# Will this change to a Trainium2 kernel pass its check?

The kernel runs 3 model parts in a row (tinyllama, hgrn, minicpm2) on the 8 cores of one Trainium2 chip. It is written with Tile and Bass and kept as a source tree under src/, which a build step joins into one file. The check builds it, runs it in the instruction-level simulator with the race detector on, and compares the outputs with a reference. The source before the change passes.

## The change

~~~diff
--- a/src/schedule.py
+++ b/src/schedule.py
@@ -33,36 +33,46 @@
 def prompt(cx, t, h, m):
     three = range(3)
     projects, attends, outputs, x1s, ins, outs, t.ends = ([f(cx, t, i) for i in three] for f in (t_project.project, t_attend.attend, t_output.output, t_output.finish, t_in.ffn_in, t_out.ffn_out, t_out.finish))
+    entries = [t_entry.entry(cx, t, i) for i in three]
+    cx.stream.advance()
+    t_weights.rotary(cx, t.p)
     t.vectors.clear()
-    cx.stream.advance()
     cx.consts.identity(t.gains.load, cx.consts.load_masks)
     cx.exchange.open()
     t.own.load()
     t_weights.own_columns(cx, t.p)
     t.gains.turn()
-    t_entry.entry(cx, t, 0)
+    run(entries[0])
     x, here = cx.stream.get("x0")
     warm(cx, 8, x[:, 0:512], here)
     cx.stream.free("x0", *t.x_read[0], cx.pe.now())
     cx.consts.shape_mask()
     t_weights.shape_rotary(cx, t.p)
-    step(projects[0])
-    t_entry.entry(cx, t, 1)
+    step(projects[0], projects[0])
+    keep_warm(cx, 7)
     run(projects[0])
-    step(attends[0], projects[1], attends[0])
-    t_entry.entry(cx, t, 2)
+    keep_warm(cx, 2)
+    step(attends[0])
+    step(entries[1])
+    step(attends[0])
+    keep_warm(cx, 2)
+    step(projects[1])
+    step(attends[0])
+    run(entries[1])
     cx.stream.free("x1", *t.x_read[1])
+    run(attends[0])
+    step(projects[1])
+    step(entries[2])
+    run(outputs[0], projects[1], entries[2])
     cx.stream.free("x2", *t.x_read[2])
-    run(projects[1], attends[0])
-    step(attends[1])
-    run(outputs[0])
-    step(projects[2], attends[1])
-    run(projects[2], attends[1])
+    step(projects[2], attends[1], projects[2], attends[1], attends[1])
+    run(projects[2])
     step(attends[2])
-    run(outputs[1])
+    run(attends[1], outputs[1])
     t.own.turn()
     step(attends[2], attends[2])
-    run(x1s[0], attends[2], outputs[2])
+    run(attends[2])
+    run(x1s[0], outputs[2])
     t_in.join_columns(cx, t)
     weave(ins[0], x1s[1], pause(5), x1s[2])
     t.vectors.load(t.vectors.cleared)
@@ -77,6 +87,9 @@
     run(outs[1])
     weave(outs[2], pause(1), t.ends[0])
     run(t.ends[1])
+def keep_warm(cx, count):
+    w, here = cx.stream.get("w_q")
+    warm(cx, count, w[:, 0:2, :].rearrange("p k n -> p (k n)"), here)
 def recurrence(cx, t, h):
     three = range(3)
     h.glu_done, h.trail_free = t.glu_done, [t.down[2]]
--- a/src/states.py
+++ b/src/states.py
@@ -30,8 +30,7 @@
     return t, h, m
 def order_of_loads(cx, t, h, ti, hi, mi):
     gate = lambda marks, i: Gate(lambda: marks.get(i))
-    x_qkv, wo_up, down = (lambda v: (v[:4], v[4:-3], v[-3:]))(t_weights.loads(cx, ti))
+    first, down = (lambda v: (v[:-3], v[-3:]))(t_weights.loads(cx, ti))
     hgrn, minicpm2 = h_weights.loads(hi), m_weights.loads(mi)
-    rotary = lambda: t_weights.rotary(cx, t.p)
-    return [*x_qkv, rotary, *wo_up, gate(t.x1all, 1), *down, *hgrn[:-1], gate(h.x1all, 0), hgrn[-1], *minicpm2]
+    return [*first, gate(t.x1all, 1), *down, *hgrn[:-1], gate(h.x1all, 0), hgrn[-1], *minicpm2]
 
--- a/src/tinyllama/attend.py
+++ b/src/tinyllama/attend.py
@@ -4,7 +4,11 @@
 PAIRS = ((0, 1), (2, 3))
 def attend(cx, s, i):
     nc, p, n = cx.nc, s.p, T * (i + 1)
-    ready = _softmax(cx, s, i, n)
+    weighed = _weigh(cx, s, i, n)
+    yield
+    ready = {}
+    for heads, rs, sm, end in weighed:
+        ready.update(zip(heads, normalize(cx, [p.p[:, h, 0:n] for h in heads], rs, sm, end)))
     yield
     turned = [_turned(cx, s, i, n, pair, [ready[h] for h in pair]) for pair in PAIRS]
     yield
@@ -19,11 +23,11 @@
     cx.arena.wide.give(out, end)
     s.attended[i] = m
     s.mixT[i] = end
-def _softmax(cx, s, i, n):
+def _weigh(cx, s, i, n):
     nc, p = cx.nc, s.p
     groups = ((0, 2), (1, 3)) if 2 * n <= 512 else ((0,), (1,), (2,), (3,))
     cols = p.soft_cols[:, 12 * i : 12 * i + 12]
-    ready, at = {}, 0
+    topped, weighed, at = [], [], 0
     for heads in groups:
         bank, free = cx.arena.wide.take()
         cx.hold(nc.tensor, *free, s.qkT[i], cx.consts.mask_ready)
@@ -35,12 +39,13 @@
             inst = nc.tensor.matmul(f[:, j, :], q, k, start=False, stop=True, skip_group_check=True)
         m = cx.pe.tick(inst)
         nm, sm, rs = (cols[:, 4 * c + at : 4 * c + at + len(heads)] for c in range(3))
-        top = tops(cx, f, nm, m)
+        topped.append((bank, heads, f, nm, sm, rs, tops(cx, f, nm, m)))
+        at += len(heads)
+    for bank, heads, f, nm, sm, rs, top in topped:
         end = exps(cx, [p.p[:, h, 0:n] for h in heads], f, nm, sm, top, *(s.p_read.get(h) for h in heads))
         cx.arena.wide.give(bank, end)
-        ready.update(zip(heads, normalize(cx, [p.p[:, h, 0:n] for h in heads], rs, sm, end)))
-        at += len(heads)
-    return ready
+        weighed.append((heads, rs, sm, end))
+    return weighed
 def _turned(cx, s, i, n, pair, ready):
     nc, p = cx.nc, s.p
     bank, free = cx.arena.small.take()
--- a/src/tinyllama/entry.py
+++ b/src/tinyllama/entry.py
@@ -15,6 +15,7 @@
         end = cx.dve.tick(nc.vector.tensor_tensor(p.hT[i][:, k0 : k0 + 8, :], bank.h.rearrange("p (k t) -> p k t", t=128), gain, ALU.mult))
         cx.arena.small.give(bank, end)
         s.hT[i].append(end)
+    yield
     ss, mean, r = (p.cols[:, 3 * i + j : 3 * i + j + 1] for j in range(3))
     squared = squares(cx, p.wide_junk[:], x[:], ss, here)
     s.r[i] = inverse_root(cx, r, mean, ss, D, squared)
--- a/src/tinyllama/project.py
+++ b/src/tinyllama/project.py
@@ -14,6 +14,8 @@
         lo += width
         if i == 2:
             cx.stream.free(n, m)
+        if n == "w_q":
+            yield
     s.projected[i] = m
     heads = bank.f[:, 0 : QUERY + E].rearrange("p (h e) -> p h e", e=E)
     read, end = rotate(cx, rot[:, 0:5, :], heads, p.cos[:, i, :], p.sin[:, i, :], r, p.first[:], p.second[:], m, s.r[i], p.ready, s.turned.get(i - 2))
--- a/src/tinyllama/weights.py
+++ b/src/tinyllama/weights.py
@@ -46,7 +46,7 @@
 def rotary(cx, p):
     ins, sem = cx.inputs("tinyllama"), cx.tc.alloc_semaphore("tinyllama_rotary")
     for j, n in enumerate(("cos", "sin")):
-        cx.nc.sync.dma_start(out=p.cs[:, :, j, :], in_=ins[n].rearrange("(i p) e -> p i e", p=128)).then_inc(sem, 16)
+        cx.nc.gpsimd.dma_start(out=p.cs[:, :, j, :], in_=ins[n].rearrange("(i p) e -> p i e", p=128)).then_inc(sem, 16)
     p.cs_in = Mark(sem, 32)
 def shape_rotary(cx, p):
     dve = cx.nc.vector
~~~

## Review

The change reorders the prompt phase, splits softmax into two loops and moves the rotary load to the gpsimd queue. What does the load order in states.py hand to the stream?

~~~text
$ cat -n src/states.py | sed -n '1,60p'
1	from types import SimpleNamespace
2	from src.common.consts import Consts
3	from src.common.stream import Gate, Stream
4	from src.common.vectors import Vectors, own_rows
5	from src.hgrn import plan as h_plan, weights as h_weights
6	from src.minicpm2 import plan as m_plan, weights as m_weights
7	from src.tinyllama import plan as t_plan, weights as t_weights
8	def states(cx):
9	    t, h, m = SimpleNamespace(), SimpleNamespace(), SimpleNamespace()
10	    ti, hi, mi = cx.inputs("tinyllama"), cx.inputs("hgrn"), cx.inputs("minicpm2")
11	    cx.consts = Consts(cx)
12	    names, pieces = own_rows(h_weights.vectors(hi) + m_weights.vectors(mi))
13	    t.vectors = h.vectors = m.vectors = Vectors(cx, "late", names, pieces, cx.nc.gpsimd)
14	    t.own = Vectors(cx, "own_g", ["g", "g+"], t_weights.own_pieces(cx, ti), cx.nc.gpsimd)
15	    t.gains = Vectors(cx, "gains", range(16), t_weights.gain_pieces(ti), cx.nc.scalar, step=4)
16	    t.mixed, t.x1all, t.y0T, h.mixed, h.x1all, h.parts = {}, {}, {}, {}, {}, {}
17	    cx.stream = Stream(cx, order_of_loads(cx, t, h, ti, hi, mi))
18	    t.p = t_plan.plan(cx)
19	    h.p = h_plan.plan(cx, t.p)
20	    m.p = m_plan.plan(cx, h.p)
21	    for s, names in (
22	        (t, "x_read r hT projected turned v qkT p_read pT_read attended mixT x1 x1_turned hid parts down y0 rows"),
23	        (h, "prepared s x1 x1_turned hid y1"),
24	    ):
25	        for n in names.split():
26	            setattr(s, n, {})
27	    t.glu_done, t.next = None, h.p
28	    h.y0T, h.y0, h.trailed, h.done, h.gate_free = t.y0T, t.y0, [None, None], [None, None], [None, None]
29	    m.keys, h.rows = {}, []
30	    return t, h, m
31	def order_of_loads(cx, t, h, ti, hi, mi):
32	    gate = lambda marks, i: Gate(lambda: marks.get(i))
33	    x_qkv, wo_up, down = (lambda v: (v[:4], v[4:-3], v[-3:]))(t_weights.loads(cx, ti))
34	    hgrn, minicpm2 = h_weights.loads(hi), m_weights.loads(mi)
35	    rotary = lambda: t_weights.rotary(cx, t.p)
36	    return [*x_qkv, rotary, *wo_up, gate(t.x1all, 1), *down, *hgrn[:-1], gate(h.x1all, 0), hgrn[-1], *minicpm2]
~~~

The change adds a second yield to the project generator after w_q. How many gaps does project.py have before the change, and does it hold a bank across them?

~~~text
$ cat -n src/tinyllama/project.py | sed -n '1,60p'
1	from src.common.pipes import chain, turn
2	from src.common.rope import rotate
3	from src.common.types import ACT
4	from src.tinyllama.config import E, KEYS, QKV, QUERY, SCORE_SCALE, T
5	def project(cx, s, i):
6	    nc, p = cx.nc, s.p
7	    hT, r, rot = p.hT[i], p.cols[:, 3 * i + 2 : 3 * i + 3], p.rot[i % 2]
8	    bank, free = cx.arena.wide.take()
9	    lo, waits = 0, {0: [*free, s.hT[i][0]], 8: [s.hT[i][1]]}
10	    for n, width in (("w_q", QUERY), ("w_k", KEYS), ("w_v", KEYS)):
11	        w, here = cx.stream.get(n)
12	        waits[0].append(here)
13	        m = cx.pe.tick(chain(cx, bank.f[:, lo : lo + width], [(hT[:, k, :], w[:, k, :]) for k in range(16)], waits))
14	        lo += width
15	        if i == 2:
16	            cx.stream.free(n, m)
17	    s.projected[i] = m
18	    heads = bank.f[:, 0 : QUERY + E].rearrange("p (h e) -> p h e", e=E)
19	    read, end = rotate(cx, rot[:, 0:5, :], heads, p.cos[:, i, :], p.sin[:, i, :], r, p.first[:], p.second[:], m, s.r[i], p.ready, s.turned.get(i - 2))
20	    cx.hold(nc.vector, end)
21	    end = cx.dve.tick(nc.vector.tensor_copy(rot[:, 5, :], rot[:, 4, :]))
22	    cx.hold(nc.scalar, read)
23	    s.v[i] = cx.act.tick(nc.scalar.activation(p.v[:, i, :], bank.f[:, QUERY + E : QKV], ACT.Copy, scale=r))
24	    cx.arena.wide.give(bank, s.v[i])
25	    yield
26	    flat = rot[:].rearrange("p h e -> p (h e)")
27	    bank, m = turn(cx, [(lambda h, b=b: h[:, T * b : T * b + T], flat[:, 128 * b : 128 * b + 128]) for b in range(3)], end)
28	    s.turned[i] = m
29	    t = slice(T * i, T * i + T)
30	    blocks = bank.h[:, 0:384].rearrange("p (b t) -> p b t", t=T)
31	    cx.hold(nc.scalar, m)
32	    cx.act.tick(nc.scalar.activation(p.qkT[:, 0:2, t], blocks[:, 0:2, :], ACT.Copy, scale=SCORE_SCALE))
33	    s.qkT[i] = cx.act.tick(nc.scalar.activation(p.qkT[:, 2, t], blocks[:, 2, :], ACT.Copy))
34	    cx.arena.small.give(bank, s.qkT[i])
~~~

The change splits the softmax of attend.py into two loops over the wide banks. Which banks, marks and gaps does the old attend hold?

~~~text
$ cat -n src/tinyllama/attend.py | sed -n '1,80p'
1	from src.common.softmax import exps, normalize, tops
2	from src.common.types import ACT
3	from src.tinyllama.config import HEADS, T
4	PAIRS = ((0, 1), (2, 3))
5	def attend(cx, s, i):
6	    nc, p, n = cx.nc, s.p, T * (i + 1)
7	    ready = _softmax(cx, s, i, n)
8	    yield
9	    turned = [_turned(cx, s, i, n, pair, [ready[h] for h in pair]) for pair in PAIRS]
10	    yield
11	    out, free = cx.arena.wide.take()
12	    cx.hold(nc.tensor, *free, *s.v.values())
13	    for pair, mark in zip(PAIRS, turned):
14	        m = _mix(cx, s, i, pair, out, mark)
15	        if pair is PAIRS[0]:
16	            yield
17	    cx.hold(nc.vector, m)
18	    end = cx.dve.tick(nc.vector.tensor_copy(p.mixT[i][:], out.f[:, 0:256]))
19	    cx.arena.wide.give(out, end)
20	    s.attended[i] = m
21	    s.mixT[i] = end
22	def _softmax(cx, s, i, n):
23	    nc, p = cx.nc, s.p
24	    groups = ((0, 2), (1, 3)) if 2 * n <= 512 else ((0,), (1,), (2,), (3,))
25	    cols = p.soft_cols[:, 12 * i : 12 * i + 12]
26	    ready, at = {}, 0
27	    for heads in groups:
28	        bank, free = cx.arena.wide.take()
29	        cx.hold(nc.tensor, *free, s.qkT[i], cx.consts.mask_ready)
30	        f = bank.f[:, 0 : n * len(heads)].rearrange("p (h n) -> p h n", n=n)
31	        nc.tensor.matmul(f[:, :, n - T : n], cx.consts.eye[:], cx.consts.mask[:].unsqueeze(1).to_broadcast([128, len(heads), T]), start=True, stop=False, skip_group_check=True)
32	        for j, h in enumerate(heads):
33	            lo = 64 * (h % 2)
34	            q, k = p.qkT[lo : lo + 64, h // 2, n - T : n], p.qkT[lo : lo + 64, 2, 0:n]
35	            inst = nc.tensor.matmul(f[:, j, :], q, k, start=False, stop=True, skip_group_check=True)
36	        m = cx.pe.tick(inst)
37	        nm, sm, rs = (cols[:, 4 * c + at : 4 * c + at + len(heads)] for c in range(3))
38	        top = tops(cx, f, nm, m)
39	        end = exps(cx, [p.p[:, h, 0:n] for h in heads], f, nm, sm, top, *(s.p_read.get(h) for h in heads))
40	        cx.arena.wide.give(bank, end)
41	        ready.update(zip(heads, normalize(cx, [p.p[:, h, 0:n] for h in heads], rs, sm, end)))
42	        at += len(heads)
43	    return ready
44	def _turned(cx, s, i, n, pair, ready):
45	    nc, p = cx.nc, s.p
46	    bank, free = cx.arena.small.take()
47	    cx.hold(nc.tensor, *free, *ready)
48	    for j, h in enumerate(pair):
49	        for b in range(i + 1):
50	            at = n * j + T * b
51	            inst = nc.tensor.transpose(bank.h[:, at : at + T], p.p[:, h, T * b : T * b + T], cx.consts.eye[:])
52	    m = cx.pe.tick(inst)
53	    s.p_read.update({h: m for h in pair})
54	    cx.hold(nc.scalar, m, *(s.pT_read.get(h) for h in pair))
55	    out = p.pT[:, pair[0] : pair[1] + 1, 0:n]
56	    end = cx.act.tick(nc.scalar.activation(out, bank.h[:, 0 : 2 * n].rearrange("p (h n) -> p h n", n=n), ACT.Copy))
57	    cx.arena.small.give(bank, end)
58	    return end
59	def _mix(cx, s, i, pair, out, turned):
60	    nc, p = cx.nc, s.p
61	    cx.hold(nc.tensor, turned)
62	    for b in range(i + 1):
63	        for h in pair:
64	            lo, c = 64 * (h % 2), T * (h // 2)
65	            inst = nc.tensor.matmul(out.f[lo : lo + 64, c : c + T], p.v[:, b, :], p.pT[:, h, T * b : T * b + T], start=b == 0, stop=b == i)
66	    m = cx.pe.tick(inst)
67	    s.pT_read.update({h: m for h in pair})
68	    return m
~~~

The change turns entry into a generator with one gap. What does entry.py take, free and record on each side of that gap?

~~~text
$ cat -n src/tinyllama/entry.py | sed -n '1,40p'
1	from src.common.norm import inverse_root, squares
2	from src.common.pipes import turn
3	from src.common.types import ALU
4	from src.tinyllama.config import D, STEP
5	def entry(cx, s, i):
6	    nc, p = cx.nc, s.p
7	    x, here = cx.stream.get(f"x{i}")
8	    s.hT[i] = []
9	    for half in range(2):
10	        k0 = 8 * half
11	        cols = [512 * (k // STEP) + k % STEP for k in range(k0, k0 + 8)]
12	        bank, m = turn(cx, [(lambda h, k=k: h[:, 128 * k : 128 * k + 128], x[:, c : c + 512 - STEP + 1 : STEP]) for k, c in enumerate(cols)], here)
13	        gain = s.gains.cols[:, k0 : k0 + 8].unsqueeze(2).to_broadcast([128, 8, 128])
14	        cx.hold(nc.vector, m, s.gains.ready)
15	        end = cx.dve.tick(nc.vector.tensor_tensor(p.hT[i][:, k0 : k0 + 8, :], bank.h.rearrange("p (k t) -> p k t", t=128), gain, ALU.mult))
16	        cx.arena.small.give(bank, end)
17	        s.hT[i].append(end)
18	    ss, mean, r = (p.cols[:, 3 * i + j : 3 * i + j + 1] for j in range(3))
19	    squared = squares(cx, p.wide_junk[:], x[:], ss, here)
20	    s.r[i] = inverse_root(cx, r, mean, ss, D, squared)
21	    s.x_read[i] = m, squared
~~~

The two softmax loops may now hold several banks at once. Which lines of src define the arena, and take and give from its wide and small pools?

~~~text
$ grep -rnE 'arena|class .*(Arena|Banks|Pool)|def (take|give)' src
src/minicpm2/output.py:9:    bank, free = cx.arena.wide.take()
src/minicpm2/output.py:15:    cx.arena.wide.give(bank, s.x1)
src/minicpm2/values.py:17:    cx.arena.small.give(bank, end)
src/minicpm2/values.py:18:    out, free = cx.arena.wide.take()
src/minicpm2/values.py:33:    cx.arena.wide.give(out, end)
src/minicpm2/project.py:16:    bank, free = cx.arena.wide.take()
src/minicpm2/project.py:22:    cx.arena.wide.give(bank, s.v)
src/minicpm2/project.py:31:    cx.arena.small.give(bank, s.operands)
src/minicpm2/plan.py:5:    tile, arena = cx.arena.tile, cx.arena
src/minicpm2/plan.py:14:    arena.reuse("early", 13312)
src/minicpm2/plan.py:22:    arena.reuse("work", 6144)
src/minicpm2/ffn.py:16:        bank, free = cx.arena.wide.take()
src/minicpm2/ffn.py:23:        cx.arena.wide.give(b, read, end)
src/minicpm2/ffn.py:27:    cx.arena.small.give(bank, end)
src/minicpm2/ffn.py:32:    bank, free = cx.arena.wide.take()
src/minicpm2/ffn.py:38:    cx.arena.wide.give(bank, end)
src/minicpm2/cache.py:18:        cx.arena.small.give(bank, s.keys[i])
src/minicpm2/scores.py:13:        bank, free = cx.arena.wide.take()
src/minicpm2/scores.py:32:        cx.arena.wide.give(bank, end)
src/minicpm2/entry.py:8:    (rows, free_rows), (cols, free_cols) = cx.arena.wide.take(), cx.arena.small.take()
src/minicpm2/entry.py:19:    cx.arena.small.give(cols, end)
src/minicpm2/entry.py:22:    cx.arena.wide.give(rows, s.res)
src/common/norm.py:21:    bank, free = cx.arena.small.take()
src/common/norm.py:26:    cx.arena.small.give(bank, end)
src/common/reduce.py:10:        bank, free = cx.arena.wide.take()
src/common/reduce.py:23:        cx.arena.wide.give(bank, end)
src/common/reduce.py:29:    bank, free = cx.arena.wide.take()
src/common/arena.py:13:    def __init__(self, arena, tensor):
src/common/arena.py:14:        self.arena, self.tensor, self.name, self.shape = arena, tensor, tensor.name, tensor.shape
src/common/arena.py:16:        self.arena.touched[self.name] = self
src/common/arena.py:24:    def take(self):
src/common/arena.py:26:    def give(self, bank, *marks):
src/common/arena.py:28:class Arena:
src/common/arena.py:33:        self.slab = stack.enter_context(nc.sbuf_tensor("arena", [128, pad + sum(AREAS.values())], U8))
src/common/stream.py:25:        size = cx.arena.end["ring"] - cx.arena.start["ring"]
src/common/stream.py:38:            x.tile = cx.arena.tile("ring", x.name, x.shape, at=lo)
src/common/consts.py:7:        tile = cx.arena.tile
src/common/vectors.py:7:        self.stage = cx.arena.tile("const", name + "_rows", [self.rows, 128 * step])
src/common/vectors.py:8:        self.cols = cx.arena.tile("const", name + "_cols", [128, len(names)], F32)
src/common/vectors.py:21:        bank, free = cx.arena.small.take()
(81 lines in all)
~~~

attend.py lines 24 to 42 take and give one wide bank per group; the changed code takes each group's bank before giving one, four at n = 384, and projects[2] holds one across attends[1]. The hazards are wide banks shared or missing, and reused rot, p, pT or scratch losing a wait. How many wide and small banks does the arena give, and in what order?

~~~text
$ cat -n src/common/arena.py | sed -n '1,80p'
1	from src.common.types import BF16, F32, U8
2	AREAS = {
3	    "const": 7040,
4	    "ring": 121600,
5	    "early": 20128,
6	    "flow": 10368,
7	    "mix": 12288,
8	    "entry": 12416,
9	    "parts": 12288,
10	    "work": 16512,
11	}
12	class Placed:
13	    def __init__(self, arena, tensor):
14	        self.arena, self.tensor, self.name, self.shape = arena, tensor, tensor.name, tensor.shape
15	    def __getitem__(self, key):
16	        self.arena.touched[self.name] = self
17	        return self.tensor[key]
18	class Bank(Placed):
19	    f = property(lambda self: self[:])
20	    h = property(lambda self: self[:].bitcast(BF16))
21	class Ring:
22	    def __init__(self, banks):
23	        self.left = [(b, ()) for b in banks]
24	    def take(self):
25	        return self.left.pop(0)
26	    def give(self, bank, *marks):
27	        self.left.append((bank, marks))
28	class Arena:
29	    def __init__(self, nc, stack):
30	        self.nc, self.touched = nc, {}
31	        pad = -nc.sbuf_base % 32
32	        base = nc.sbuf_base + pad
33	        self.slab = stack.enter_context(nc.sbuf_tensor("arena", [128, pad + sum(AREAS.values())], U8))
34	        self.start, self.end, self.used = {}, {}, {}
35	        for name, size in AREAS.items():
36	            self.start[name], self.end[name], self.used[name] = base, base + size, base
37	            base += size
38	        self.banks = [Bank(self, stack.enter_context(nc.psum_tensor(f"bank{i}", [128, 512], F32))) for i in range(8)]
39	        self.small, self.wide = Ring(self.banks[0:2]), Ring(self.banks[2:8])
40	    def tile(self, area, name, shape, dtype=BF16, at=None):
41	        size = (4 if dtype == F32 else 2) * _product(shape[1:])
42	        offset = self.used[area] if at is None else self.start[area] + at
43	        assert offset + size <= self.end[area], f"{name}: {size} bytes at {offset - self.start[area]} of area {area}"
44	        if at is None:
45	            self.used[area] = -(-(offset + size) // 32) * 32
46	        return Placed(self, self.nc.alloc_sbuf_tensor_at(name, list(shape), dtype, offset=offset))
47	    def reuse(self, area, at=0):
48	        self.used[area] = self.start[area] + at
49	def _product(xs):
50	    n = 1
51	    for x in xs:
52	        n *= x
53	    return n
~~~

entries[1] and entries[2] now run squares and inverse_root after other stages. Which engines and scratch tiles do these norm helpers use?

~~~text
$ cat -n src/common/norm.py | sed -n '1,50p'
1	from src.common.types import ACT, ALU, AX, EPS, F32
2	def squares(cx, junk, x, out, *after):
3	    cx.hold(cx.nc.scalar, cx.squared, *after)
4	    cx.squared = cx.act.tick(cx.nc.scalar.activation(junk, x, ACT.Square, accum_out=out))
5	    return cx.squared
6	def inverse_root(cx, out, mean, ss, width, *after):
7	    nc, n = cx.nc, out.shape[0]
8	    cx.hold(nc.vector, *after)
9	    m = cx.dve.tick(nc.vector.tensor_scalar(mean, ss, 1.0 / width, EPS, ALU.mult, ALU.add))
10	    cx.hold_pool(m, cx.consts.ready)
11	    return cx.pool.tick(nc.gpsimd.tensor_tensor(out, mean, cx.consts.minus_half[0:n], ALU.pow))
12	def gathered_root(cx, cols, every, slots, width, n, *after):
13	    nc = cx.nc
14	    pitch = every.shape[2] // 2
15	    parts = every[0:n].rearrange("p c f -> p (c f)").bitcast(F32).rearrange("p (c f) -> p f c", f=pitch)[:, pitch - 1, 0:slots]
16	    cx.hold(nc.vector, *after)
17	    m = cx.dve.tick(nc.vector.tensor_reduce(cols[:, 0:1], parts, AX.X, ALU.add))
18	    return inverse_root(cx, cols[:, 2:3], cols[:, 1:2], cols[:, 0:1], width, m)
19	def row(cx, out, scale, *after):
20	    nc = cx.nc
21	    bank, free = cx.arena.small.take()
22	    cx.hold(nc.tensor, *free, cx.consts.ready, *after)
23	    m = cx.pe.tick(nc.tensor.matmul(bank.f[:, 0:128], scale.to_broadcast([128, 128]), cx.consts.eye32[:], start=True, stop=True))
24	    cx.hold(nc.scalar, m)
25	    end = cx.act.tick(nc.scalar.activation(out, bank.f[:, 0:128], ACT.Copy))
26	    cx.arena.small.give(bank, end)
27	    return end
~~~

The reordered stages share tiles of one plan. Which TinyLlama tiles are placed where, and which of them share bytes?

~~~text
$ cat -n src/tinyllama/plan.py | sed -n '1,70p'
1	from types import SimpleNamespace
2	from src.common.types import F32
3	def plan(cx):
4	    tile, three = cx.arena.tile, range(3)
5	    p = SimpleNamespace()
6	    p.cs = tile("const", "cs", [128, 3, 2, 32])
7	    p.cos, p.sin = tile("const", "cosf", [128, 3, 64], F32), tile("const", "sinf", [128, 3, 64], F32)
8	    p.cols = tile("const", "cols", [128, 16], F32)
9	    p.soft_cols = tile("const", "soft_cols", [128, 36], F32)
10	    p.junk = tile("early", "junk", [128, 256], F32)
11	    p.hT = [tile("early", f"hT{i}", [128, 16, 128]) for i in three]
12	    p.qkT = tile("early", "qkT", [128, 3, 384])
13	    p.v = tile("early", "v", [128, 3, 64])
14	    p.first, p.second = (tile("early", n, [128, 5, 64], F32) for n in ("first", "second"))
15	    p.rot = [tile("early", f"rot{i}", [128, 6, 64]) for i in range(2)]
16	    cx.arena.reuse("early", 1024)
17	    p.glu = [tile("early", f"glu{i}", [128, 512], F32) for i in three]
18	    p.row = [tile("early", f"row{i}", [128, 128], F32) for i in three]
19	    cx.arena.reuse("early", 13312)
20	    p.hid = [tile("early", f"hid{i}", [128, 768]) for i in three]
21	    p.y0m = [tile("early", f"y0m{i}", [128, 258]) for i in three]
22	    p.mixT = [tile("flow", f"mixT{i}", [128, 256]) for i in three]
23	    p.x1 = tile("flow", "x1", [128, 3, 256], F32)
24	    p.x1m = [tile("flow", f"x1m{i}", [128, 258]) for i in three]
25	    p.y0 = [tile("flow", f"y0_{i}", [128, 256]) for i in three]
26	    p.xb = [tile("flow", f"xb{i}", [128, 256]) for i in range(2)]
27	    p.xown = tile("flow", "xown", [128, 3, 256])
28	    p.mixed = [tile("mix", f"mixed{i}", [128, 8, 256]) for i in three]
29	    p.x1all = [tile("entry", f"x1all{i}", [128, 8, 258]) for i in three]
30	    p.parts = [tile("parts", f"parts{i}", [128, 8, 256]) for i in three]
31	    p.wide_junk = tile("entry", "wide_junk", [128, 2048], at=0)
32	    p.stage = [tile("work", f"stage{i}", [128, 8, 256]) for i in range(2)]
33	    p.stage.append(tile("work", "stage2", [128, 8, 256], at=8192))
34	    p.p = tile("work", "p", [128, 4, 384])
35	    p.pT = tile("work", "pT", [128, 4, 384])
36	    return p
~~~

arena.py line 39 gives six wide banks, so four at once fit. plan.py lines 31 to 35 place wide_junk on the start of area entry, under x1all0, and stage2 at 8192, under p and pT. entries[2] now runs its squares after outputs[0]. What do output and finish wait on, and who writes x1all and stage2?

~~~text
$ cat -n src/tinyllama/output.py | sed -n '1,70p'
1	from src.common.norm import squares
2	from src.common.pipes import turn_out
3	from src.common.reduce import add_parts, groups_of, send_partial
4	from src.common.types import ALU, F32
5	from src.tinyllama.config import NEXT, REST, T
6	def output(cx, s, i):
7	    p = s.p
8	    w, here = cx.stream.get("wo")
9	    lhs = [p.mixT[i][:, 128 * k : 128 * k + 128] for k in range(2)]
10	    s.mixed[i] = yield from send_partial(cx, f"mix{i}", p.stage[i % 2], p.mixed[i], groups_of(NEXT, REST), lhs, [w[:, k, :] for k in range(2)], here, s.mixT[i], *cx.exchange.ends(f"mix{i - 2}"))
11	    if i == 2:
12	        cx.stream.free("wo", cx.pe.now())
13	def finish(cx, s, i):
14	    nc, p = cx.nc, s.p
15	    bank, m = add_parts(cx, p.mixed[i], slice(0, T), s.mixed[i])
16	    cx.hold(nc.vector, m, p.xown_in, s.x1_turned.get(i - 2))
17	    xb = p.xb[i % 2]
18	    b = cx.dve.tick(nc.vector.tensor_tensor(xb[:], bank.f[:, 0:256], p.xown[:, i, :], ALU.add))
19	    s.x1[i] = cx.dve.tick(nc.vector.tensor_tensor(p.x1[:, i, :], bank.f[:, 0:256], p.xown[:, i, :], ALU.add))
20	    cx.arena.wide.give(bank, s.x1[i])
21	    yield
22	    end = turn_out(cx, xb, 256, p.x1m[i], s.own.cols[:], b, s.own.ready)
23	    s.x1_turned[i] = cx.pe.now()
24	    stat = squares(cx, p.junk[:], p.x1[:, i, :], p.x1m[i][:].bitcast(F32)[:, 128:129], s.x1[i])
25	    s.x1all[i] = cx.exchange.gather(f"x1{i}", p.x1all[i][:], p.x1m[i][:], end, stat)
~~~

Where does the exchange class live and which lines open it, send, and wait for arrivals?

~~~text
$ grep -rnE 'wide_junk|x1all|exchange|def (send|open|scatter|gather|arrived|finish|hold_pool|remote)' src
src/states.py:16:    t.mixed, t.x1all, t.y0T, h.mixed, h.x1all, h.parts = {}, {}, {}, {}, {}, {}
src/states.py:36:    return [*x_qkv, rotary, *wo_up, gate(t.x1all, 1), *down, *hgrn[:-1], gate(h.x1all, 0), hgrn[-1], *minicpm2]
src/minicpm2/output.py:18:    s.x1all = cx.exchange.gather("x13", p.xall[1][:], p.xm[1][:], end, stat)
src/minicpm2/values.py:34:    s.mixall = cx.exchange.gather("mix3", p.mixall[:], p.mix[:].rearrange("p g i c -> p (g i c)"), end)
src/minicpm2/ffn.py:12:    joined = join_halves(cx, x[:], N, N, s.x1all)
src/minicpm2/ffn.py:13:    r = gathered_root(cx, p.cols[0:N, 0:3], x[:], 8, D, N, s.x1all)
src/minicpm2/ffn.py:17:        m = cx.pe.tick(chain(cx, bank.f[0:N, 0:FF], [(t, w[:, k, FF * h : FF * h + FF]) for k, t in enumerate(operand(x))], {0: [*free, here, s.x1all], 8: [joined]}))
src/minicpm2/ffn.py:28:    s.hall = cx.exchange.gather("hid3", p.hall[:], p.hT[:], end)
src/minicpm2/ffn.py:39:    s.y2all = cx.exchange.gather("y2", p.y2all[:], p.y2[:], end)
src/minicpm2/entry.py:24:    s.xall = cx.exchange.gather("x3", p.xall[0][:], p.xm[0][:], end, stat)
src/schedule.py:30:            cx.exchange.finish()
src/schedule.py:39:    cx.exchange.open()
src/schedule.py:85:    part = cx.exchange.ends("part")
src/schedule.py:87:    h.msg_free, h.flow_free = cx.exchange.ends("y0"), [t.y0[2]]
src/schedule.py:94:    out = lambda i, slot, *before: h_out.ffn_out(cx, h, i, slot, *cx.exchange.ends(*before))
src/schedule.py:95:    weave(ins[0], h_output.output(cx, h, 2, 0, *cx.exchange.ends("s0")), pause(4), h.x1s[1])
src/schedule.py:123:    h_out.send_rows(cx, h, (2,), m.mixall, m.x1all)
src/schedule.py:127:def arrived(cx, tiles, marks):
src/common/norm.py:12:def gathered_root(cx, cols, every, slots, width, n, *after):
src/common/reduce.py:7:def send_partial(cx, name, stage, every, groups, lhs, weights, *after):
src/common/reduce.py:26:    return cx.exchange.scatter(name, every[:], stage[:].rearrange("p c n -> p (c n)"), *ends)
src/common/exchange.py:11:    def gather(self, name, every, mine, *after):
src/common/exchange.py:13:    def scatter(self, name, every, mine, *after):
src/common/exchange.py:38:    def open(self):
src/common/exchange.py:44:    def finish(self):
src/common/context.py:3:from src.common.exchange import Exchange
src/common/context.py:12:        self.exchange = Exchange(self)
src/common/context.py:30:    def hold_pool(self, *marks):
src/tinyllama/ffn_out.py:13:    s.parts[i] = yield from send_partial(cx, f"part{i}", p.stage[slot], p.parts[i], groups_of(NEXT, REST), hid, rows, *here, s.hid[i], s.attended[2], *cx.exchange.ends("mix"))
src/tinyllama/ffn_out.py:18:def finish(cx, s, i):
src/tinyllama/ffn_out.py:28:    s.y0T[i] = cx.exchange.gather(f"y0t{i}", s.next.y0T[i][:], p.y0m[i][:], out, stat)
src/tinyllama/ffn_out.py:29:def send_rows(cx, s):
src/tinyllama/ffn_out.py:34:    s.rows = [cx.exchange.to_first("rows", pairs, *s.y0.values())]
src/tinyllama/output.py:10:    s.mixed[i] = yield from send_partial(cx, f"mix{i}", p.stage[i % 2], p.mixed[i], groups_of(NEXT, REST), lhs, [w[:, k, :] for k in range(2)], here, s.mixT[i], *cx.exchange.ends(f"mix{i - 2}"))
src/tinyllama/output.py:13:def finish(cx, s, i):
src/tinyllama/output.py:25:    s.x1all[i] = cx.exchange.gather(f"x1{i}", p.x1all[i][:], p.x1m[i][:], end, stat)
src/tinyllama/plan.py:29:    p.x1all = [tile("entry", f"x1all{i}", [128, 8, 258]) for i in three]
src/tinyllama/plan.py:31:    p.wide_junk = tile("entry", "wide_junk", [128, 2048], at=0)
src/tinyllama/ffn_in.py:20:    x, arrived = p.x1all[i], s.x1all[i]
src/tinyllama/entry.py:19:    squared = squares(cx, p.wide_junk[:], x[:], ss, here)
(47 lines in all)
~~~

output.py line 10 shows stage[i % 2], so outputs[2] uses stage 0, and stage2 at 8192 is left to ffn_out.py line 13 with s.attended[2]. finish gathers x1all0 at line 25, into the bytes of wide_junk. What orders a remote write of x1all0 after a local squares on wide_junk in the exchange?

~~~text
$ cat -n src/common/exchange.py | sed -n '1,80p'
1	from functools import reduce
2	from operator import and_
3	from concourse.replica_groups import get_cc_xor_peer_info
4	from src.common.order import Mark
5	from src.common.types import F32, I32
6	NODE = 128
7	class Exchange:
8	    ARRIVALS = 16
9	    def __init__(self, cx):
10	        self.cx, self.sent = cx, []
11	    def gather(self, name, every, mine, *after):
12	        return self._send(name, every, mine, after, repeat="R p f -> S p R f")
13	    def scatter(self, name, every, mine, *after):
14	        return self._send(name, every, mine, after, rearrange="R p (S f) -> S p R f")
15	    def _send(self, name, every, mine, after, **pattern):
16	        cx, pool = self.cx, self.cx.nc.gpsimd
17	        arrived, done = (cx.tc.alloc_semaphore(f"{name}_{end}") for end in ("in", "out"))
18	        cx.hold(pool, *after)
19	        pool.remote_dma_broadcast_einops(every.bitcast(I32), mine.bitcast(I32), remote_sem=arrived, local_sem=done, **pattern)
20	        end = Mark(done, pool.remote_dma_broadcast_local_sem_inc)
21	        self.sent.append((name, end))
22	        return Mark(arrived, self.ARRIVALS)
23	    def to_first(self, name, tiles, *after):
24	        cx, pool = self.cx, self.cx.nc.gpsimd
25	        arrived, done = (cx.tc.alloc_semaphore(f"{name}_{end}") for end in ("in", "out"))
26	        cx.hold(pool, *after)
27	        for arm in pool.switch_core_id(n=NODE):
28	            routes = [get_cc_xor_peer_info(arm.logical - arm.logical % 8 + r, r) for r in range(8)]
29	            mask = reduce(and_, (x.peer_dma_mask for x in routes))
30	            each, mine = len(tiles) * mask.bit_count(), routes[arm.logical % 8]
31	            for every, own in tiles:
32	                lo, n = arm.logical % 8 * own.shape[1], own.shape[1]
33	                pool.remote_dma(every[:, lo : lo + n], own, remote_sem=arrived, local_sem=done, pid=mine.peer_pid, routing_id=mine.peer_routing_id, dma_engine_mask=mask)
34	            if arm.logical % 8:
35	                pool.sem_inc(arrived, 8 * each)
36	        self.sent.append((name, Mark(done, each)))
37	        return Mark(arrived, 8 * each)
38	    def open(self):
39	        cx, t = self.cx, self.cx.consts.minus_half
40	        every = cx.arena.tile("const", "hello", [128, 8, 1], F32)
41	        self.opened = self.gather("hello", every[:], t[:], cx.consts.half_ready)
42	    def ends(self, *kinds):
43	        return [end for name, end in self.sent if name.startswith(kinds)]
44	    def finish(self):
45	        self.cx.hold(self.cx.nc.gpsimd, self.opened, *self.ends(""))
~~~

exchange.py lines 15 to 22 hold only local marks. scatter is called from reduce.py line 26 with the ends of a partial. On which engines do send_partial and add_parts work, how many gaps has the first, and which marks does the scatter wait on?

~~~text
$ cat -n src/common/reduce.py | sed -n '1,60p'
1	from src.common.types import ACT
2	def groups_of(own, rest=0):
3	    out = [(slice(2 * own * j, 2 * own * (j + 1)), lambda t, j=j: t[:, 2 * j : 2 * j + 2, 0:own], own) for j in range(4)]
4	    if rest:
5	        out.append((slice(8 * own, 8 * (own + rest)), lambda t: t[:, :, own : own + rest], rest))
6	    return out
7	def send_partial(cx, name, stage, every, groups, lhs, weights, *after):
8	    nc, pe, ends = cx.nc, cx.nc.tensor, []
9	    for j, (cols, part, shape) in enumerate(groups):
10	        bank, free = cx.arena.wide.take()
11	        cx.hold(pe, *free, *after)
12	        width = cols.stop - cols.start
13	        for k, (lhsT, w) in enumerate(zip(lhs, weights)):
14	            inst = pe.matmul(bank.f[:, 0:width], lhsT, w[:, cols], start=k == 0, stop=k == len(lhs) - 1)
15	        m = cx.pe.tick(inst)
16	        src = bank.f[:, 0:width].rearrange("p (c n) -> p c n", n=shape)
17	        if j % 2:
18	            cx.hold(nc.vector, m, *after)
19	            end = cx.dve.tick(nc.vector.tensor_copy(part(stage), src))
20	        else:
21	            cx.hold(nc.scalar, m, *after)
22	            end = cx.act.tick(nc.scalar.activation(part(stage), src, ACT.Copy))
23	        cx.arena.wide.give(bank, end)
24	        ends.append(end)
25	        yield
26	    return cx.exchange.scatter(name, every[:], stage[:].rearrange("p c n -> p (c n)"), *ends)
27	def add_parts(cx, every, rows, arrived):
28	    pe, n = cx.nc.tensor, every.shape[2]
29	    bank, free = cx.arena.wide.take()
30	    cx.hold(pe, *free, arrived, cx.consts.ready)
31	    for c in range(8):
32	        inst = pe.matmul(bank.f[0 : rows.stop - rows.start, 0:n], cx.consts.eye[:, rows], every[:, c, :], start=c == 0, stop=c == 7)
33	    return bank, cx.pe.tick(inst)
~~~

With entries[2] after outputs[0], squares on wide_junk no longer precedes the mix0 scatter that lets other cores send x10 into x1all0. The question for this run: does a remote write of x1all0 meet the unordered squares of tile 2 on wide_junk?

## Verdict

1. The change splits entry, so the squares of tile 2 (ACT, write wide_junk) are issued after outputs[0] in run(outputs[0], projects[1], entries[2]). Before, t_entry.entry(cx, t, 2) at schedule.py 53 preceded run(outputs[0]) at 58.
2. plan.py 29 and 31 put x1all0 first in area entry and wide_junk at 0: 2048 x 2 = 4096 bytes against 8 x 258 x 2 = 4128, so they share bytes.
3. Other cores write x1all0 by the gather of output.py 25. exchange.py 18 holds local marks only. finish(0) needs from a peer its mix0 arrival (reduce.py 30).
4. Before, the ACT copies of outputs[0] came after the squares, and scatter mix0 waited on them (reduce.py 22 to 26), so mix0 proved the junk writes done. Now mix0 leaves first; mix1 is not awaited by finish(0). Nothing orders a peer's x10 write after these squares. This risk weighs most and likely fires.
5. Wide banks: arena.py 39 gives six; attends[2] takes four, attends[1] two beside one of projects[2]: closed.
6. p, pT and rot keep p_read, pT_read and turned waits (attend.py 39, 54; project.py 19); stage2 waits on attended[2] (ffn_out.py 13): closed.

Forecast: data race.

## The check

~~~text
tile_stack_tinyllama_hgrn_minicpm2.py: 46 modules, 1594 lines
E   concourse.bass_interp.WorkerRaceCondition: Worker process crashed during simulation: 1 (exit code 1), 2 (exit code 1), 3 (exit code 1), 4 (exit code 1), 5 (exit code 1), 6 (exit code 1), 7 (exit code 1), 8 (exit code 1)
E   Worker 1 raised bass_rust.RaceCondition: Multi-core race on timed_kernel/x1all0_175: prior op issued by core 0, current op issued by core 1 (detected on core 0)
E   WRITE(timed_kernel/x1all0_175) without proper synchronization with prior op WRITE(timed_kernel/wide_junk_181) which is core 0 Activation instruction #24, but this WRITE is only synchronized with core 0 Activation instructions through #21.
E   Prior Instruction I-658 : ACT Activation wait:S[stream6]>=16 out=[dt.bfloat16@timed_kernel/wide_junk_181_set:[[2048, 128], [1, 2048]], dt.float32@timed_kernel/cols_135_set+6:[[16, 128], [1, 1]]] in=[dt.bfloat16@timed_kernel/x2_113_set:[[2048, 128], [1, 2048]], 0, 1, 0] func=ActivationFunctionType.Square  update:S[act]++1 layer=timed_kernel
E   Current Instruction I-926 :  PL RemoteDMABroadcastHostgenTriggerAnt wait:S[act]>=42 out=[dt.int32@timed_kernel/x1all0_175_set:[[1032, 128], [1, 1032]]] in=[dt.int32@timed_kernel/x1m0_163_set:[[129, 128], [1, 129]]] contiguous_bytes=516 remote_sem=134 remote_sem_name=x10_in local_sem_update=SyncUpdate(sync_type='semaphore', id=135, ant_name='x10_out', update_mode='sem-add-imm', update_value=16, update_reg=None) src_stride_d=0 src_stride_i=262144 src_stride_j=0 dst_stride_s=516 dst_stride_i=262144 dst_stride_j=0 dim_i=128 dim_j=1 dst_shared=False cce=0 cce_dtype=0 replica_group_size=8 port_peer_only=False  layer=timed_kernel
E   Prior WRITE AP: PhysicalAccessPattern(ap=[[2048, 128], [1, 2048]], offset=0, dtype=dt.bfloat16, dynamic_ap_info=None, memref='timed_kernel/wide_junk_181', memsetref='timed_kernel/wide_junk_181_set', shape_register=None, bass_ap=None)
E   Current WRITE AP: PhysicalAccessPattern(ap=[[1032, 128], [1, 129]], offset=129, dtype=dt.int32, dynamic_ap_info=None, memref='timed_kernel/x1all0_175', memsetref='timed_kernel/x1all0_175_set', shape_register=None, bass_ap=None)
E   Shadow view of prior WRITE:67
E   Shadow view of current WRITE:552
E   Prior Instruction Traceback:
E     File "test_sim_stack_tinyllama_hgrn_minicpm2.py", line 1161, in test_tile_stack_tinyllama_hgrn_minicpm2
E       _rtest()
E     File "test_sim_stack_tinyllama_hgrn_minicpm2.py", line 867, in test_tile_stack_tinyllama_hgrn_minicpm2
E       _ret = tile_stack_tinyllama_hgrn_minicpm2_kernel(tc, ins, outs)
E     File "src/main.py:6, in tile_stack_tinyllama_hgrn_minicpm2_kernel
E       schedule__build(tc, ins, outs)
E     File "src/schedule.py:15, in schedule__build
E       schedule__prompt(cx, t, h, m)
E     File "src/schedule.py:66, in schedule__prompt
E       common_order__run(outputs[0], projects[1], entries[2])
E     File "src/common/order.py:28, in common_order__run
E       for _ in s:
E     File "src/tinyllama/entry.py:20, in tinyllama_entry__entry
E       squared = common_norm__squares(cx, p.wide_junk[:], x[:], ss, here)
E     File "src/common/norm.py:4, in common_norm__squares
E       cx.squared = cx.act.tick(cx.nc.scalar.activation(junk, x, common_types__ACT.Square, accum_out=out))
E   Current Instruction Traceback:
E     File "test_sim_stack_tinyllama_hgrn_minicpm2.py", line 1161, in test_tile_stack_tinyllama_hgrn_minicpm2
E       _rtest()
E     File "test_sim_stack_tinyllama_hgrn_minicpm2.py", line 867, in test_tile_stack_tinyllama_hgrn_minicpm2
E       _ret = tile_stack_tinyllama_hgrn_minicpm2_kernel(tc, ins, outs)
E     File "src/main.py:6, in tile_stack_tinyllama_hgrn_minicpm2_kernel
E       schedule__build(tc, ins, outs)
E     File "src/schedule.py:15, in schedule__build
E       schedule__prompt(cx, t, h, m)
E     File "src/schedule.py:75, in schedule__prompt
E       common_order__run(x1s[0], outputs[2])
E     File "src/common/order.py:28, in common_order__run
E       for _ in s:
E     File "src/tinyllama/output.py:25, in tinyllama_output__finish
...
E       pool.remote_dma_broadcast_einops(every.bitcast(common_types__I32), mine.bitcast(common_types__I32), remote_sem=arrived, local_sem=done, **pattern)
E     File "concourse/bass.py", line 830, in remote_dma_broadcast_einops
E   (The other workers' errors are in this exception's `raised`, and on stderr.)
1 failed
~~~

## Finding the cause

The result answered the last question: the x10 write of core 1 meets ACT write I-658 on wide_junk, ordered only through ACT 21 while the write is 24. Moving wide_junk off the gathered bytes keeps the new order. Which tiles of src lie in area work, where stage1 begins at 4096?

~~~text
$ grep -rnE '"work"|stage|wide_junk' src
src/minicpm2/plan.py:22:    arena.reuse("work", 6144)
src/minicpm2/plan.py:23:    p.first, p.second = (tile("work", n, [N, GROUPS + 1, 64], F32) for n in ("first3", "second3"))
src/minicpm2/plan.py:24:    p.rot = tile("work", "rot3", [N, GROUPS + 1, 2, 64])
src/minicpm2/plan.py:25:    p.v = tile("work", "v3new", [N, 64])
src/minicpm2/plan.py:26:    p.k = tile("work", "k3new", [128, PAIRS])
src/minicpm2/plan.py:27:    p.q = tile("work", "q3", [128, PAIRS * 78])
src/minicpm2/plan.py:28:    p.p = tile("work", "prob3", [ROWS, 641])
src/minicpm2/plan.py:29:    p.new = tile("work", "new3", [ROWS, N])
src/minicpm2/plan.py:30:    p.pT = tile("work", "pT3", [128, 6, ROWS])
src/minicpm2/plan.py:31:    p.silu = tile("work", "silu3", [N, FF], F32)
src/minicpm2/plan.py:32:    p.hid = tile("work", "hid3", [N, FF])
src/common/reduce.py:7:def send_partial(cx, name, stage, every, groups, lhs, weights, *after):
src/common/reduce.py:19:            end = cx.dve.tick(nc.vector.tensor_copy(part(stage), src))
src/common/reduce.py:22:            end = cx.act.tick(nc.scalar.activation(part(stage), src, ACT.Copy))
src/common/reduce.py:26:    return cx.exchange.scatter(name, every[:], stage[:].rearrange("p c n -> p (c n)"), *ends)
src/common/arena.py:10:    "work": 16512,
src/common/order.py:26:def run(*stages):
src/common/order.py:27:    for s in stages:
src/common/order.py:30:def step(*stages):
src/common/order.py:31:    for s in stages:
src/common/order.py:36:def at_gap(stage, *args):
src/common/order.py:37:    stage(*args)
src/common/vectors.py:7:        self.stage = cx.arena.tile("const", name + "_rows", [self.rows, 128 * step])
src/common/vectors.py:10:        self.cleared = self.cx.pool.tick(self.cx.nc.gpsimd.memset(self.stage[:], 0.0))
src/common/vectors.py:16:            dst = self.stage[rows, cols] if isinstance(rows, slice) else self.stage[rows : rows + 1, cols]
src/common/vectors.py:24:            inst = nc.tensor.transpose(bank.h[:, 32 * j : 32 * j + n], self.stage[:, j : 128 * step : step], cx.consts.eye[0:n, 0:n])
src/tinyllama/ffn_out.py:13:    s.parts[i] = yield from send_partial(cx, f"part{i}", p.stage[slot], p.parts[i], groups_of(NEXT, REST), hid, rows, *here, s.hid[i], s.attended[2], *cx.exchange.ends("mix"))
src/tinyllama/output.py:10:    s.mixed[i] = yield from send_partial(cx, f"mix{i}", p.stage[i % 2], p.mixed[i], groups_of(NEXT, REST), lhs, [w[:, k, :] for k in range(2)], here, s.mixT[i], *cx.exchange.ends(f"mix{i - 2}"))
src/tinyllama/plan.py:31:    p.wide_junk = tile("entry", "wide_junk", [128, 2048], at=0)
src/tinyllama/plan.py:32:    p.stage = [tile("work", f"stage{i}", [128, 8, 256]) for i in range(2)]
src/tinyllama/plan.py:33:    p.stage.append(tile("work", "stage2", [128, 8, 256], at=8192))
src/tinyllama/plan.py:34:    p.p = tile("work", "p", [128, 4, 384])
src/tinyllama/plan.py:35:    p.pT = tile("work", "pT", [128, 4, 384])
src/tinyllama/entry.py:20:    squared = squares(cx, p.wide_junk[:], x[:], ss, here)
src/hgrn/ffn_out.py:8:    s.parts[i] = yield from send_partial(cx, f"half{i}", p.stage[slot], p.parts[i], groups_of(OWN), hid, [w[:, k, :] for k in range(BLOCKS)], here, s.hid[i], *free)
src/hgrn/output.py:10:    s.mixed[i] = yield from send_partial(cx, f"s{i}", p.stage[slot], p.mixed[i], groups_of(OWN), lhs, [w[:, 0, :], w[0:HALF, 1, :]], here, *s.s[i], *free)
src/hgrn/plan.py:12:    p.gate = tile("work", "gate_a", [128, 3, 128], F32, at=8192), tile("work", "gate_b", [64, 3, 128], F32, at=9728)
src/hgrn/plan.py:13:    p.soft = tile("work", "soft_a", [128, 3, 128], F32, at=11264), tile("work", "soft_b", [64, 3, 128], F32, at=12800)
src/hgrn/plan.py:14:    p.hid = [tile("work", f"hid2_{i}", [128, 512], at=at) for i, at in enumerate((6144, 7168, 14336))]
src/hgrn/plan.py:15:    p.stage = [tile("work", f"stage_h{i}", [128, 8, 192], at=3072 * i) for i in range(2)]
~~~

The list answers it: in area work stage1 takes bytes 4096 to 8192 and p starts at 8192; besides these and TinyLlama's stage0, stage2 and pT, the tiles there are of HGRN and MiniCPM2, and arrivals of x1all do not land there. Will the check pass with wide_junk placed over stage1, whose writers follow attends[1]?

The message names a write by core 1 of x1all0 (I-926, semaphore x10_in) against core 0's ACT Square I-658 on wide_junk; the write is ordered through ACT 21, the Square is ACT 24. plan.py lines 29 and 31 put both tiles at the start of area entry. The change set it off with the yield in entry.py and run(outputs[0], projects[1], entries[2]) at schedule.py line 66: scatter mix0 leaves before the squares of tile 2. A peer's finish(0) waits for mix0 and then gathers x10, so its arrival proves nothing of those squares. In area work at 4096 the junk shares bytes with stage1, local memory. outputs[1] writes stage1 after mixT[1], whose PE work waits for ACT copies in attends[1] that follow the squares.

~~~diff
--- a/src/tinyllama/plan.py
+++ b/src/tinyllama/plan.py
@@ -28,7 +28,7 @@
     p.mixed = [tile("mix", f"mixed{i}", [128, 8, 256]) for i in three]
     p.x1all = [tile("entry", f"x1all{i}", [128, 8, 258]) for i in three]
     p.parts = [tile("parts", f"parts{i}", [128, 8, 256]) for i in three]
-    p.wide_junk = tile("entry", "wide_junk", [128, 2048], at=0)
+    p.wide_junk = tile("work", "wide_junk", [128, 2048], at=4096)
     p.stage = [tile("work", f"stage{i}", [128, 8, 256]) for i in range(2)]
     p.stage.append(tile("work", "stage2", [128, 8, 256], at=8192))
     p.p = tile("work", "p", [128, 4, 384])
~~~

The check likely passes: no peer write reaches the new bytes of wide_junk, and the writes of stage1 in outputs[1] come after the three squares by way of mixT[1]. The new order of the prompt phase stays as the change made it.

~~~text
tile_stack_tinyllama_hgrn_minicpm2.py: 46 modules, 1594 lines
Relative error of output 0 in the simulator: 4.346e-03
Relative error of output 1 in the simulator: 6.054e-03
Relative error of output 2 in the simulator: 5.971e-03
1 passed
~~~

## Why

In src/tinyllama/plan.py the tiles wide_junk and x1all0 both began at the start of area entry. The change put a yield into entry.py and finished entries[2] after outputs[0], so the scatter mix0 no longer waited for an ACT copy issued after the tile 2 squares. A peer's finish(0) waits for mix0, then gathers x10 into x1all0. The check raised RaceCondition: core 1's write was synchronized with core 0's ACT instructions through #21, while the Square on wide_junk was #24. With only wide_junk moved, to area work at 4096, the check passed.

Sharing x1all0's bytes held while all three squares preceded the ACT copies that mix0 waited for, and failed once tile 2's followed them; junk over the locally written stage1 held with the squares before outputs[1].

Read before the verdict: src/states.py:1-60, src/tinyllama/project.py:1-60, src/tinyllama/attend.py:1-80, src/tinyllama/entry.py:1-40, src/common/arena.py:1-80, src/common/norm.py:1-50, src/tinyllama/plan.py:1-70, src/tinyllama/output.py:1-70, src/common/exchange.py:1-80, src/common/reduce.py:1-60.
